# Will this change to a Trainium2 kernel pass its check?

The kernel runs 3 model parts in a row (beit, qwen317, starcoder3) on the 8 cores of one Trainium2 chip. It is written with Tile and Bass and kept as a source tree under src/, which a build step joins into one file. The check builds it, runs it in the instruction-level simulator with the race detector on, and compares the outputs with a reference. The source before the change passes.

## The change

~~~diff
--- a/src/beit/mlp.py
+++ b/src/beit/mlp.py
@@ -58,11 +58,12 @@
 def send(k, x, tiles, ends):
     for w in ends:
         k.nc.gpsimd.wait_ge(k.s.fw[w % 2], 2 * (w // 2) + 2)
-    exchange.scatter(k, x, tiles_of(k, "bgot", tiles), tiles_of(k, "bpart", tiles))
+    exchange.scatter(k, x, tiles_of(k, "bgot" if tiles[0] >= 3 else "blate", tiles), tiles_of(k, "bpart", tiles))
 def leave(k, at, x_in, tiles):
     t, n, o = k.t, at.n, own(k, tiles)
     for x in x_in:
         k.nc.tensor.wait_ge(k.s.got[x], 16)
-    sums = fold(k, n, [tiles_of(k, "bgot", (m,))[:, 0, :] for m in tiles], 8)
+    got = tiles_of(k, "bgot" if tiles[0] >= 3 else "blate", tiles)
+    sums = fold(k, n, [got[:, i, :] for i in range(len(tiles))], 8)
     return residual.add(k, at._replace(n=n + 1), n, sums, "ls_m", o.start, o.stop, t.by[:, o, :])
 
--- a/src/beit/plan.py
+++ b/src/beit/plan.py
@@ -11,14 +11,15 @@
     *stack(arena.BEIT_W, 0, 1, ("bqkv_w", [128, 3, 8, 128], BF), ("bo_w", [128, 1024], BF)),
     *stack(arena.BEIT_W + 8_192, 0, 4, ("bup_w", [128, 8, 512], BF), ("bdown_w", [128, 4, 1024], BF)),
     *stack(arena.ACTS, 0, 0, ("bx", [128, 5, 1024], BF), ("bh0", [128, 8, 640], BF), ("bxn", [128, 2, 1024], BF)),
-    *stack(arena.ACTS, 1, 5, ("bgot_r", [128, 3, 1024], BF)),
+    *stack(arena.ACTS, 1, 2, ("bgot_r", [128, 3, 1024], BF)),
+    *stack(6_144, 4, 7, ("blate", [128, 3, 1024], BF)),
     *stack(arena.ACTS + 6_144, 1, 2, ("bgot_l", [128, 2, 1024], BF)),
     *stack(arena.ACTS + 10_240, 1, 4, ("bhall_r", [128, 384, 8], BF)),
     *stack(arena.ACTS + 16_384, 1, 2, ("bhall_l", [128, 256, 8], BF)),
     *stack(arena.ACTS + 20_480, 1, 1, ("bpts", [128, 2, 640], BF), ("bmix", [128, 128], BF)),
     *stack(arena.ACTS + 24_576, 0, 4, ("bpart_r", [128, 3, 1024], BF)),
     *stack(arena.ACTS + 30_720, 0, 2, ("bpart_l", [128, 2, 1024], BF)),
-    *stack(arena.ACTS + 34_816, 0, 5, ("bxt", [128, 80, 8], F32)),
+    *stack(arena.ACTS + 34_816, 0, 7, ("bxt", [128, 80, 8], F32)),
     *stack(arena.ACTS + 37_376, 0, 4, ("bhs", [128, 80, 8], BF)),
     *stack(arena.ACTS + 38_656, 0, 1, ("bqkv", [128, 5, 384], BF), ("bqkt", [128, 3, 640], BF), ("bpos", [128, 2, 1152], BF), ("bp", [128, 2, 2, 640], BF)),
     *stack(arena.ACTS + 38_656, 2, 4, ("bhr", [128, 2, 512], BF), ("bhidt", [128, 2, 512], BF)),
@@ -51,6 +52,8 @@
     i = VECTORS.index(name)
     return (k.t.bvecf if f32 else k.t.bvec)[:, 8 * i:8 * i + 8]
 def tiles_of(k, name, tiles):
+    if name == "blate":
+        return k.t.blate[:]
     last = tiles[0] >= 3
     whole = getattr(k.t, f"{name}_{'l' if last else 'r'}")[:]
     size = whole.shape[1] // (2 if last else 3)
--- a/src/qwen317/plan.py
+++ b/src/qwen317/plan.py
@@ -15,7 +15,7 @@
            ("qp", [128, 4, 256], BF), ("qpts", [128, 2, 512], BF), ("qmix", [128, 2, 256], BF)),
     *stack(A + 62_720, 0, 3, ("qcg", [128, 2, 3, 128], F32), ("qsg", [128, 2, 3, 128], F32), ("qcs", [128, 2, 2, 64], BF), ("qg", [128, 2, 128], BF)),
     *stack(A + 62_720, 5, 9, ("qrows", [33, 3072], BF)),
-    *stack(6_400, 2, 3, ("qz", [128, 256, 8], BF)),
+    *stack(6_144, 2, 3, ("qz", [128, 256, 8], BF)),
     *stack(A + 42_752, 4, 5, ("qhall", [128, 256, 16], BF)),
     *stack(A + 50_944, 2, 5, ("qhs", [128, 32, 16], BF), ("qzs", [128, 32, 8], BF)),
     *stack(A + 52_480, 2, 6, ("qx", [128, 32, 16], F32)),
--- a/src/schedule.py
+++ b/src/schedule.py
@@ -25,8 +25,8 @@
             at = beit_front(k)
             at, turned = beit_handover(k, at)
             at, *before = qwen_attention(k, at, turned)
-            at, y0 = qwen_mlp(k, at, *before)
-            star_mlp(k, at, y0)
+            at = qwen_mlp(k, at, *before)
+            star_mlp(k, at)
             finish(k)
         with tc.If(nc.sync.partition_id() == 0):
             for i in range(2):
@@ -177,16 +177,13 @@
             if i == h == 0:
                 norm.table(k)
                 at = q_tok.enter_finish(k, at, 1, 14)
-                nc.gpsimd.wait_ge(s.got[14], 16)
-                b_mlp.send(k, 12, (0, 1, 2), [beit_down])
     at = q_mlp.down(k, at._replace(w=w + 2), 0, w + 1, 10)
     q_attn.send(k, 15, 0, (at.w - 2, at.w - 1))
-    at = b_mlp.leave(k, at, (12,), (0, 1, 2))
-    by_done, w = (s.nd, at.dve), at.w
+    nc.gpsimd.wait_ge(s.got[15], 16)
+    b_mlp.send(k, 12, (0, 1, 2), [beit_down])
+    w = at.w
     for h in range(2):
         q_mlp.block(k, w, w, 1, 0, h, 14)
-    at = rows(k, at, t.by[:], t.brows[:], by_done, (by_act, by_act))
-    y0 = (at.n - 2, at.n - 1)
     stream.issue(k, star.loads(k, 2, ((s.pw, 2 * w + 2),)))
     q_mlp.block(k, w + 1, w, 1, 1, 0, 14)
     norm.table(k)
@@ -199,15 +196,16 @@
     at = s_tok.arrive_finish(k, step[0]._replace(w=w + 2), 0, 17)
     stream.issue(k, star.loads(k, 3, ((s.pw, 2 * at.w), (s.got[17], 16))))
     at = q_mlp.down(k, at, 1, w + 1, 11)
+    nc.gpsimd.wait_ge(s.sent[12], 16)
     q_attn.send(k, 16, 1, (at.w - 2, at.w - 1))
     nc.gpsimd.wait_ge(s.pw, 2 * at.w)
     exchange.grant(k, 1)
-    return at, y0
+    return at
 def publish(k, x, y, out, ends):
     for n in ends:
         k.nc.gpsimd.wait_ge(k.s.fn[n % 4], n // 4 + 1)
     exchange.gather_rows(k, x, y[:, :].rearrange("(m r p) f -> m r p f", p=16, r=8), out)
-def star_mlp(k, at, y0):
+def star_mlp(k, at):
     nc, s, t = k.nc, k.s, k.t
     w = at.w
     for h in range(2):
@@ -224,11 +222,12 @@
     nc.gpsimd.wait_ge(s.credit[1], 16)
     at = s_tok.arrive_center(k, at, 1)
     at = s_mlp.down(k, at, 0, 0, turned, 21)
-    nc.gpsimd.wait_ge(s.sent[12], 16)
     at = s_tok.arrive_finish(k, at, 1, 18)
     for i in (1, 2):
         at = s_mlp.down(k, at, 0, i, turned, 21 + i)
-    publish(k, 19, k.y[0], t.brows[:], y0)
+    at = b_mlp.leave(k, at, (12,), (0, 1, 2))
+    at = rows(k, at, t.by[:], t.brows[:], (s.nd, at.dve), (by_act, by_dve))
+    publish(k, 19, k.y[0], t.brows[:], (at.n - 2, at.n - 1))
     at = rows(k, at, t.qy[:], t.qrows[:32, :2048], y1_done, (by_act, by_dve))
     for n in (at.n - 4, at.n - 3):
         nc.scalar.wait_ge(s.fn[n % 4], n // 4 + 1)
--- a/src/starcoder3/plan.py
+++ b/src/starcoder3/plan.py
@@ -5,7 +5,7 @@
 A, Q = arena.ACTS, arena.QWEN_W
 ROWS = [
     *stack(14_848, 0, 9, ("srow", [1, 768], BF)),
-    *stack(6_144, 0, 9, ("pick", [33, 32], BF)),
+    *stack(17_664, 0, 9, ("pick", [33, 32], BF)),
     *stack(Q, 4, 7, ("sup0_w", [128, 16, 768], BF)),
     *stack(arena.BEIT_W + 12_288, 5, 7, ("sup1_w", [128, 8, 768], BF)),
     *stack(Q + 24_576, 6, 7, ("sdown_w", [128, 6, 3072], BF)),
~~~

## Review

In src/schedule.py the diff moves scatter 12 of the Beit tile group (0, 1, 2) later within qwen_mlp, behind send 15, and moves its leave from qwen_mlp to star_mlp. This read opens the hunks at lines 157 to 236: in which order do the gpsimd waits, the sends, the rows calls and the stream loads stand before the change?

~~~text
$ cat -n src/schedule.py | sed -n '157,236p'
157	                for x in (5, 6):
158	                    eng.wait_ge(s.sent[x], 16)
159	        at = q_attn.project(k, at, m, n, 10 + m)
160	    done = (s.pw, 2 * at.w)
161	    at = q_tok.enter_finish(k, at, 0, 13)
162	    n = at.n
163	    at = b_mlp.up(k, at, 2, 4)
164	    b_mlp.activate(k, 4, n, before)
165	    at = mlp_down(k, at, 2, 4, n, 2)
166	    sent = at.w - 1
167	    return q_tok.enter_sum(k, at, 1, 11), done, sent
168	def qwen_mlp(k, at, attention_done, beit_down):
169	    nc, s, t = k.nc, k.s, k.t
170	    stream.issue(k, qwen.loads(k, 4, (s.got[13], 16)))
171	    stream.issue(k, star.loads(k, 0, (attention_done,)))
172	    stream.issue(k, star.loads(k, 1, ((s.got[15], 16),)))
173	    w = at.w
174	    for i in range(2):
175	        for h in range(2):
176	            q_mlp.block(k, w + i, w, 0, i, h, 13)
177	            if i == h == 0:
178	                norm.table(k)
179	                at = q_tok.enter_finish(k, at, 1, 14)
180	                nc.gpsimd.wait_ge(s.got[14], 16)
181	                b_mlp.send(k, 12, (0, 1, 2), [beit_down])
182	    at = q_mlp.down(k, at._replace(w=w + 2), 0, w + 1, 10)
183	    q_attn.send(k, 15, 0, (at.w - 2, at.w - 1))
184	    at = b_mlp.leave(k, at, (12,), (0, 1, 2))
185	    by_done, w = (s.nd, at.dve), at.w
186	    for h in range(2):
187	        q_mlp.block(k, w, w, 1, 0, h, 14)
188	    at = rows(k, at, t.by[:], t.brows[:], by_done, (by_act, by_act))
189	    y0 = (at.n - 2, at.n - 1)
190	    stream.issue(k, star.loads(k, 2, ((s.pw, 2 * w + 2),)))
191	    q_mlp.block(k, w + 1, w, 1, 1, 0, 14)
192	    norm.table(k)
193	    n = at.n
194	    at = s_tok.arrive_sum(k, q_tok.leave(k, at, 0, 15), 0, n)
195	    step = [at]
196	    def center():
197	        step[0] = s_tok.arrive_center(k, step[0], 0)
198	    q_mlp.block(k, w + 1, w, 1, 1, 1, 14, center)
199	    at = s_tok.arrive_finish(k, step[0]._replace(w=w + 2), 0, 17)
200	    stream.issue(k, star.loads(k, 3, ((s.pw, 2 * at.w), (s.got[17], 16))))
201	    at = q_mlp.down(k, at, 1, w + 1, 11)
202	    q_attn.send(k, 16, 1, (at.w - 2, at.w - 1))
203	    nc.gpsimd.wait_ge(s.pw, 2 * at.w)
204	    exchange.grant(k, 1)
205	    return at, y0
206	def publish(k, x, y, out, ends):
207	    for n in ends:
208	        k.nc.gpsimd.wait_ge(k.s.fn[n % 4], n // 4 + 1)
209	    exchange.gather_rows(k, x, y[:, :].rearrange("(m r p) f -> m r p f", p=16, r=8), out)
210	def star_mlp(k, at, y0):
211	    nc, s, t = k.nc, k.s, k.t
212	    w = at.w
213	    for h in range(2):
214	        s_mlp.block(k, w, 0, h, 17)
215	    turned = at.n
216	    at = s_mlp.turn(k, at._replace(w=w + 1), 0, w)
217	    norm.table(k)
218	    n = at.n
219	    at = s_tok.arrive_sum(k, q_tok.leave(k, at, 1, 16), 1, n)
220	    y1_done = (s.fn[n % 4], n // 4 + 1)
221	    for eng in (nc.scalar, nc.vector):
222	        for x in (15, 16):
223	            eng.wait_ge(s.sent[x], 16)
224	    nc.gpsimd.wait_ge(s.credit[1], 16)
225	    at = s_tok.arrive_center(k, at, 1)
226	    at = s_mlp.down(k, at, 0, 0, turned, 21)
227	    nc.gpsimd.wait_ge(s.sent[12], 16)
228	    at = s_tok.arrive_finish(k, at, 1, 18)
229	    for i in (1, 2):
230	        at = s_mlp.down(k, at, 0, i, turned, 21 + i)
231	    publish(k, 19, k.y[0], t.brows[:], y0)
232	    at = rows(k, at, t.qy[:], t.qrows[:32, :2048], y1_done, (by_act, by_dve))
233	    for n in (at.n - 4, at.n - 3):
234	        nc.scalar.wait_ge(s.fn[n % 4], n // 4 + 1)
235	    nc.scalar.copy(t.qrows[:32, 2048:], t.qrows[:32, :1024]).then_inc(s.res2, 1)
236	    publish(k, 20, k.y[1], t.qrows[:32, :2048], range(at.n - 4, at.n))
~~~

The order is shown: send 12 (line 181), send 15 (183), leave (184), rows on brows (188), sent[12] wait (227). The change also adds a tile blate at 6_144 in src/beit/plan.py. Hazards: blate sharing bytes, longer-lived bxt, bup_w or brows being overwritten, lost waits, shifted n counts. Which other tiles with which stage numbers stand in src/beit/plan.py?

~~~text
$ cat -n src/beit/plan.py | sed -n '1,66p'
1	from concourse import bass
2	from src.common import arena
3	from src.common.arena import stack
4	from src.common.stream import by_features, by_rows
5	from src.common.types import BF, F32
6	VECTORS = ("g_a", "b_a", "b_o", "ls_a", "g_m", "b_m", "b_down", "ls_m")
7	ROWS = [
8	    *stack(1_920, 0, 9, ("bvec", [128, 64], BF), ("bvecf", [128, 64], F32), ("lsbo", [128, 8], F32), ("lsbd", [128, 8], F32),
9	           ("mx", [128, 4], F32), ("rs", [128, 4], F32), ("nsum", [128, 48], F32), ("nrstd", [128, 48], F32),
10	           ("bst", [128, 2, 2, 6], F32), ("bmv", [128, 5, 2], F32), ("brs", [128, 5], F32), ("brow", [1, 512], BF)),
11	    *stack(arena.BEIT_W, 0, 1, ("bqkv_w", [128, 3, 8, 128], BF), ("bo_w", [128, 1024], BF)),
12	    *stack(arena.BEIT_W + 8_192, 0, 4, ("bup_w", [128, 8, 512], BF), ("bdown_w", [128, 4, 1024], BF)),
13	    *stack(arena.ACTS, 0, 0, ("bx", [128, 5, 1024], BF), ("bh0", [128, 8, 640], BF), ("bxn", [128, 2, 1024], BF)),
14	    *stack(arena.ACTS, 1, 5, ("bgot_r", [128, 3, 1024], BF)),
15	    *stack(arena.ACTS + 6_144, 1, 2, ("bgot_l", [128, 2, 1024], BF)),
16	    *stack(arena.ACTS + 10_240, 1, 4, ("bhall_r", [128, 384, 8], BF)),
17	    *stack(arena.ACTS + 16_384, 1, 2, ("bhall_l", [128, 256, 8], BF)),
18	    *stack(arena.ACTS + 20_480, 1, 1, ("bpts", [128, 2, 640], BF), ("bmix", [128, 128], BF)),
19	    *stack(arena.ACTS + 24_576, 0, 4, ("bpart_r", [128, 3, 1024], BF)),
20	    *stack(arena.ACTS + 30_720, 0, 2, ("bpart_l", [128, 2, 1024], BF)),
21	    *stack(arena.ACTS + 34_816, 0, 5, ("bxt", [128, 80, 8], F32)),
22	    *stack(arena.ACTS + 37_376, 0, 4, ("bhs", [128, 80, 8], BF)),
23	    *stack(arena.ACTS + 38_656, 0, 1, ("bqkv", [128, 5, 384], BF), ("bqkt", [128, 3, 640], BF), ("bpos", [128, 2, 1152], BF), ("bp", [128, 2, 2, 640], BF)),
24	    *stack(arena.ACTS + 38_656, 2, 4, ("bhr", [128, 2, 512], BF), ("bhidt", [128, 2, 512], BF)),
25	    *stack(arena.ACTS + 56_064, 0, 0, ("bxr", [80, 1024], BF), ("bbias", [1, 384], BF)),
26	    *stack(12_288, 0, 0, ("bbiasf", [128, 384], F32)),
27	    *stack(arena.ACTS + 56_064, 1, 7, ("nx", [128, 512], F32), ("nsq", [128, 512], F32)),
28	    *stack(16_384, 2, 9, ("by", [128, 80, 8], BF)),
29	    *stack(arena.ACTS + 60_160, 5, 9, ("brows", [80, 1024], BF)),
30	]
31	def loads(k, part):
32	    ins, t = k.ins, k.t
33	    x = lambda m: (f"bx{m}", [(t.bx[:, m, :], ins["beit_x"][m * 128:m * 128 + 128, :])], None)
34	    if part == 0:
35	        yield x(0)
36	        yield x(1)
37	        for i, n in enumerate("qkv"):
38	            yield f"bw{n}", [(t.bqkv_w[:, i], ins[f"beit_w_{n}"].rearrange("(p j) n -> p j n", j=8))], None
39	        for m in range(2, 5):
40	            yield x(m)
41	        return
42	    yield "bxr", [(t.bxr[16 * m:16 * m + 16, :], ins["beit_x"][bass.ds(k.pid * 16 + m * 128, 16), :]) for m in range(5)], None
43	    rows = [ins["beit_pos_bias"][e:e + 1, 0:1152] for e in range(2)]
44	    yield "bpos", [(t.bpos[:, e, :], bass.AP(row.tensor, row.offset, [[1, 128], [1, 1152]])) for e, row in enumerate(rows)], None
45	    yield "bo_w", [(t.bo_w[:], ins["beit_w_o"][:, :])], None
46	def mlp_loads(k):
47	    ins, t = k.ins, k.t
48	    yield "bup_w", by_features(t.bup_w, ins["beit_w_up"], 0), None
49	    yield "bdown_w", by_rows(t.bdown_w, ins["beit_w_down"], 1024), None
50	def vec(k, name, f32=True):
51	    i = VECTORS.index(name)
52	    return (k.t.bvecf if f32 else k.t.bvec)[:, 8 * i:8 * i + 8]
53	def tiles_of(k, name, tiles):
54	    last = tiles[0] >= 3
55	    whole = getattr(k.t, f"{name}_{'l' if last else 'r'}")[:]
56	    size = whole.shape[1] // (2 if last else 3)
57	    a = tiles[0] - 3 * last
58	    return whole[:, a * size:(a + len(tiles)) * size, :]
~~~

In src/beit/plan.py blate takes bytes 6_144 to 12_288 per partition (3 x 1024 x 2) at stages 4 to 7, by ends at 16_384 + 80 x 8 x 2 = 17_664, and bgot_r, which ends at stage 5 in the listing, ends at stage 2 after the change. Which stack rows in all of src/ put other tiles into those low bytes or at 17_664, and which stages do they name?

~~~text
$ grep -rnE 'stack\(|^[A-Z_, ]+ = |^ {8,}.*\("[a-z0-9_]+", \[' src
src/main.py:2:ALL = ("core_a", "core_b", "hbm")
src/starcoder3/config.py:1:TILES = 2
src/starcoder3/config.py:2:WIDTH, HIDDEN, CHUNKS = 3072, 768, 24
src/starcoder3/config.py:3:EPS = 1
src/starcoder3/plan.py:5:A, Q = arena.ACTS, arena.QWEN_W
src/starcoder3/plan.py:6:ROWS = [
src/starcoder3/plan.py:7:    *stack(14_848, 0, 9, ("srow", [1, 768], BF)),
src/starcoder3/plan.py:8:    *stack(6_144, 0, 9, ("pick", [33, 32], BF)),
src/starcoder3/plan.py:9:    *stack(Q, 4, 7, ("sup0_w", [128, 16, 768], BF)),
src/starcoder3/plan.py:10:    *stack(arena.BEIT_W + 12_288, 5, 7, ("sup1_w", [128, 8, 768], BF)),
src/starcoder3/plan.py:11:    *stack(Q + 24_576, 6, 7, ("sdown_w", [128, 6, 3072], BF)),
src/starcoder3/plan.py:12:    *stack(A + 10_240, 5, 6, ("shall0", [128, 128, 24], BF)),
src/starcoder3/plan.py:13:    *stack(A + 24_576, 5, 7, ("shall1", [128, 128, 24], BF)),
src/starcoder3/plan.py:14:    *stack(A + 37_376, 5, 7, ("sx", [128, 32, 24], F32), ("shs", [128, 32, 24], BF)),
src/starcoder3/plan.py:15:    *stack(Q + 86_016, 6, 7, ("shr", [128, 2, 768], BF)),
src/starcoder3/plan.py:16:    *stack(A, 7, 7, ("spart", [128, 2, 3072], BF), ("shidt", [128, 2, 768], BF)),
src/starcoder3/plan.py:17:    *stack(A + 42_752, 7, 7, ("srows", [16, 6, 1024], BF)),
src/starcoder3/plan.py:18:    *stack(Q + 73_728, 7, 7, ("sgot", [128, 2, 3072], BF)),
src/starcoder3/plan.py:19:    *stack(arena.BEIT_W, 7, 7, *((f"sout{i}", [128, 1024], BF) for i in range(6))),
src/starcoder3/plan.py:21:UNDER_OUT = ("qact", "qhr", "qhidt", "bqkv_w", "bo_w", "bup_w", "bdown_w", "sup1_w")
src/qwen317/config.py:1:TILES = 2
src/qwen317/config.py:2:HEADS, DIM = 2, 128
src/qwen317/config.py:3:WIDTH, HIDDEN = 2048, 768
src/qwen317/config.py:4:SCALE = 0.088388348
src/qwen317/config.py:5:EPS = 0
src/qwen317/plan.py:5:VECTORS = ("qwen317_g_a", "qwen317_g_m", "starcoder3_g_m", "starcoder3_b_m")
src/qwen317/plan.py:6:STARTS = (0, 16, 32, 56, 80)
src/qwen317/plan.py:7:A = arena.ACTS
src/qwen317/plan.py:8:ROWS = [
src/qwen317/plan.py:9:    *stack(4_096, 0, 9, ("qvec", [128, 80], BF), ("qvecf", [128, 80], F32), ("qms", [128, 2, 3], F32), ("qy", [128, 32, 16], BF)),
src/qwen317/plan.py:10:    *stack(arena.QWEN_W, 0, 3, ("qqkv_w", [128, 16, 512], BF), ("qo_w", [128, 2, 2048], BF)),
src/qwen317/plan.py:11:    *stack(arena.QWEN_W + 24_576, 0, 5, ("qgu_w", [128, 2, 16, 768], BF)),
src/qwen317/plan.py:12:    *stack(arena.QWEN_W + 73_728, 4, 5, ("qdown_w", [128, 6, 2048], BF)),
src/qwen317/plan.py:13:    *stack(arena.QWEN_W + 73_728, 2, 3, ("qn", [128, 2, 3, 128], F32), ("qsw", [128, 2, 3, 128], F32), ("qrot", [128, 2, 384], BF),
src/qwen317/plan.py:14:           ("qjunk", [128, 2, 3, 128], BF), ("qv", [128, 2, 3, 128], F32), ("qkt", [128, 3, 256], BF), ("qval", [128, 2, 128], BF),
src/qwen317/plan.py:15:           ("qp", [128, 4, 256], BF), ("qpts", [128, 2, 512], BF), ("qmix", [128, 2, 256], BF)),
src/qwen317/plan.py:16:    *stack(A + 62_720, 0, 3, ("qcg", [128, 2, 3, 128], F32), ("qsg", [128, 2, 3, 128], F32), ("qcs", [128, 2, 2, 64], BF), ("qg", [128, 2, 128], BF)),
src/qwen317/plan.py:17:    *stack(A + 62_720, 5, 9, ("qrows", [33, 3072], BF)),
src/qwen317/plan.py:18:    *stack(6_400, 2, 3, ("qz", [128, 256, 8], BF)),
src/qwen317/plan.py:19:    *stack(A + 42_752, 4, 5, ("qhall", [128, 256, 16], BF)),
(91 lines in all)
~~~

That list was cut at 40 of 91 lines: it showed pick and qz in the low bytes, and shall1 (stages 5 to 7) on the bytes of bpart_r at arena.ACTS + 24_576, but not the rest of src/qwen317/plan.py or src/common. Which rows complete the low bytes and the A rows, and which lines define stack and the stage check?

~~~text
$ grep -rnE 'stack\([0-9A]|def stack|arena\.[a-z]+|^(ACTS|BEIT_W|QWEN_W)|ROWS' src
src/starcoder3/plan.py:6:ROWS = [
src/starcoder3/plan.py:7:    *stack(14_848, 0, 9, ("srow", [1, 768], BF)),
src/starcoder3/plan.py:8:    *stack(6_144, 0, 9, ("pick", [33, 32], BF)),
src/starcoder3/plan.py:12:    *stack(A + 10_240, 5, 6, ("shall0", [128, 128, 24], BF)),
src/starcoder3/plan.py:13:    *stack(A + 24_576, 5, 7, ("shall1", [128, 128, 24], BF)),
src/starcoder3/plan.py:14:    *stack(A + 37_376, 5, 7, ("sx", [128, 32, 24], F32), ("shs", [128, 32, 24], BF)),
src/starcoder3/plan.py:16:    *stack(A, 7, 7, ("spart", [128, 2, 3072], BF), ("shidt", [128, 2, 768], BF)),
src/starcoder3/plan.py:17:    *stack(A + 42_752, 7, 7, ("srows", [16, 6, 1024], BF)),
src/qwen317/plan.py:8:ROWS = [
src/qwen317/plan.py:9:    *stack(4_096, 0, 9, ("qvec", [128, 80], BF), ("qvecf", [128, 80], F32), ("qms", [128, 2, 3], F32), ("qy", [128, 32, 16], BF)),
src/qwen317/plan.py:16:    *stack(A + 62_720, 0, 3, ("qcg", [128, 2, 3, 128], F32), ("qsg", [128, 2, 3, 128], F32), ("qcs", [128, 2, 2, 64], BF), ("qg", [128, 2, 128], BF)),
src/qwen317/plan.py:17:    *stack(A + 62_720, 5, 9, ("qrows", [33, 3072], BF)),
src/qwen317/plan.py:18:    *stack(6_400, 2, 3, ("qz", [128, 256, 8], BF)),
src/qwen317/plan.py:19:    *stack(A + 42_752, 4, 5, ("qhall", [128, 256, 16], BF)),
src/qwen317/plan.py:20:    *stack(A + 50_944, 2, 5, ("qhs", [128, 32, 16], BF), ("qzs", [128, 32, 8], BF)),
src/qwen317/plan.py:21:    *stack(A + 52_480, 2, 6, ("qx", [128, 32, 16], F32)),
src/qwen317/plan.py:22:    *stack(A + 16_384, 3, 6, ("qgot", [128, 2, 2048], BF)),
src/qwen317/plan.py:23:    *stack(A + 30_720, 3, 6, ("qpart0", [128, 2048], BF)),
src/qwen317/plan.py:24:    *stack(A + 6_144, 3, 6, ("qpart1", [128, 2048], BF)),
src/schedule.py:16:        t = arena.place(nc, base, consts.ROWS + beit.ROWS + qwen.ROWS + star.ROWS)
src/common/arena.py:5:def stack(offset, born, dies, *items):
src/common/consts.py:3:ROWS = stack(
src/common/consts.py:6:) + stack(13_824, 0, 9, ("zeros", [128, 512], BF))
src/beit/plan.py:7:ROWS = [
src/beit/plan.py:8:    *stack(1_920, 0, 9, ("bvec", [128, 64], BF), ("bvecf", [128, 64], F32), ("lsbo", [128, 8], F32), ("lsbd", [128, 8], F32),
src/beit/plan.py:26:    *stack(12_288, 0, 0, ("bbiasf", [128, 384], F32)),
src/beit/plan.py:28:    *stack(16_384, 2, 9, ("by", [128, 80, 8], BF)),
~~~

The list shows these low rows: qvec from 4_096, qz, pick, zeros at 13_824, srow at 14_848, by at 16_384; the list gave src/common/arena.py:5 as the definition of stack. Where does arena.ACTS begin relative to pick at 17_664 + 64, and does the stage check order bytes at run time or only refuse an overlap?

~~~text
$ cat -n src/common/arena.py | sed -n '1,60p'
1	from types import SimpleNamespace
2	from src.common.types import BF, F32
3	SBUF = 212_640
4	FIXED, BEIT_W, ACTS, QWEN_W = 0, 18_432, 43_008, 113_664
5	def stack(offset, born, dies, *items):
6	    rows = []
7	    for name, shape, dtype in items:
8	        size = 4 if dtype is F32 else 2
9	        for d in shape[1:]:
10	            size *= d
11	        rows.append((name, shape, dtype, offset, -(-size // 32) * 32, born, dies))
12	        offset += -(-size // 32) * 32
13	    return rows
14	def check(rows):
15	    for i, (name, _, _, at, size, born, dies) in enumerate(rows):
16	        assert at + size <= SBUF, (name, at + size)
17	        for other, _, _, at2, size2, born2, dies2 in rows[:i]:
18	            assert name != other and (at + size <= at2 or at2 + size2 <= at or dies < born2 or dies2 < born), (name, other)
19	def place(nc, base, rows):
20	    check(rows)
21	    return SimpleNamespace(**{name: nc.alloc_sbuf_tensor_at(name, shape, dtype, offset=base + at) for name, shape, dtype, at, *_ in rows})
22	def wide(k, w):
23	    return k.psum[:, w % 2 * 1024:w % 2 * 1024 + 1024]
24	def narrow(k, n):
25	    b = 4 + n % 4
26	    return k.psum[:, b * 512:b * 512 + 512]
27	def narrow16(k, n):
28	    return narrow(k, n).bitcast(BF)
~~~

place calls check, which asserts the SBUF limit, distinct names, and bytes or stages that do not overlap, and then allocates; it orders nothing at run time. pick, moved to 17_664, ends at 17_728, below BEIT_W at 18_432 and ACTS at 43_008, and the plan is accepted on paper. Real order between the readers of qz and the remote writes into blate must come from semaphores. How do scatter, gather, grant and got or sent work in src/common/exchange.py?

~~~text
$ grep -rnE '.*' src/common/exchange.py
1:def scatter(k, x, out, in_):
2:    return k.nc.gpsimd.remote_dma_broadcast_einops(
3:        out, in_, remote_sem=k.s.got[x], local_sem=k.s.sent[x], rearrange="R (S p) m f -> S (R p) m f", sizes={"p": 16})
4:def gather(k, x, out, in_):
5:    return k.nc.gpsimd.remote_dma_broadcast_einops(
6:        out, in_, remote_sem=k.s.got[x], local_sem=k.s.sent[x], repeat="R p m f -> S p m R f")
7:def gather_rows(k, x, out, in_):
8:    return k.nc.gpsimd.remote_dma_broadcast_einops(
9:        out, in_, remote_sem=k.s.got[x], local_sem=k.s.sent[x], repeat="R (m p) f -> S m R p f", sizes={"p": 16})
10:def gather_tokens(k, x, out, in_):
11:    return k.nc.gpsimd.remote_dma_broadcast_einops(
12:        out, in_, remote_sem=k.s.got[x], local_sem=k.s.sent[x], repeat="R p f -> S (R p) f")
13:def grant(k, c):
14:    return k.nc.gpsimd.remote_sem_update_broadcast(remote_sem=k.s.credit[c], local_sem=k.s.credit_sent[c])
~~~

exchange.scatter and gather issue on gpsimd with got[x] at the receiver and sent[x] at the sender; grant is a separate gpsimd broadcast to credit[c]. So ordering between cores rests on got, sent and credit. Which lines of src/ read or write qz, bxt, bpart, bgot, by, pick, shall1 and the sent, got and credit semaphores that bear on scatter 12?

~~~text
$ grep -rnE 't\.(qz|bxt|by|pick|qhall|brows)\b|bpart|bgot|shall|s\.(sent|got|credit)\[|getattr|grant\(|\bfold\(|def rows' src
src/starcoder3/tokens.py:22:    exchange.gather(k, x, spread((t.shall0, t.shall1)[m][:]), t.shs[:, own, :].rearrange("p (m t) c -> p m (t c)", t=16))
src/starcoder3/tokens.py:29:            nc.tensor.wait_ge(s.got[x_in], 16)
src/starcoder3/tokens.py:36:                nc.tensor.matmul(bank, t.pick[:, 16 * m:16 * m + 16], t.qrows[:, cols], start=True, stop=False)
src/starcoder3/tokens.py:41:    exchange.gather_tokens(k, x_out, getattr(t, f"sout{3 * m + i}")[:], t.srows[:, 3 * m + i, :])
src/starcoder3/mlp.py:12:        nc.tensor.wait_ge(s.got[x], 16)
src/starcoder3/mlp.py:15:    accumulate(k, bank, lambda j: (t.shall0, t.shall1)[m][:, :, j], lambda j: up_weight(k, j, cols), 24, t.srow[:, cols]).then_inc(s.pw, 1)
src/starcoder3/plan.py:12:    *stack(A + 10_240, 5, 6, ("shall0", [128, 128, 24], BF)),
src/starcoder3/plan.py:13:    *stack(A + 24_576, 5, 7, ("shall1", [128, 128, 24], BF)),
src/qwen317/tokens.py:9:    exchange.gather(k, x, spread(t.qz[:]), t.qzs[:].rearrange("p (m t) c -> p m (t c)", t=16))
src/qwen317/tokens.py:15:    nc.tensor.wait_ge(s.got[x], 16)
src/qwen317/tokens.py:16:    sums = fold(k, n, [t.qgot[:, m, :]], 16)
src/qwen317/tokens.py:27:    exchange.gather(k, x, spread(t.qhall[:])[:, m:m + 1], t.qhs[:, own, :].rearrange("p (m t) c -> p m (t c)", t=16))
src/qwen317/tokens.py:32:    nc.tensor.wait_ge(s.got[x_in], 16)
src/qwen317/tokens.py:33:    sums = fold(k, n, [t.qgot[:, m, :]], 16)
src/qwen317/mlp.py:11:        nc.tensor.wait_ge(s.got[x], 16)
src/qwen317/mlp.py:14:    left, right = lambda j: t.qhall[:, m * 128:m * 128 + 128, j], lambda j: t.qgu_w[:, i, j, cols]
src/qwen317/mlp.py:33:    nc.scalar.wait_ge(s.sent[sent], 16)
src/qwen317/mlp.py:34:    nc.vector.wait_ge(s.sent[sent], 16)
src/qwen317/qkv.py:7:    nc.tensor.wait_ge(s.got[x], 16)
src/qwen317/qkv.py:10:    accumulate(k, wide(k, w)[:, :512], lambda j: t.qz[:, m * 128:m * 128 + 128, j], lambda j: t.qqkv_w[:, j, :], 8).then_inc(s.pw, 2)
src/schedule.py:20:        done |= {(k.s.got[21], 16): [getattr(t, n)[:] for n in star.UNDER_OUT]}
src/schedule.py:21:        done |= {(k.s.got[19 + i], 16): [k.y[i][:, :]] for i in range(2)}
src/schedule.py:22:        done |= {(k.s.got[27 + i], 16): [getattr(t, f"sout{i}")[:]] for i in range(6)}
src/schedule.py:36:                    nc.sync.dma_start(outs[2][128 * m:128 * m + 128, 1024 * i:1024 * i + 1024], getattr(t, f"sout{3 * m + i}")[:])
src/schedule.py:41:            nc.gpsimd.wait_ge(s.sent[x], 16)
src/schedule.py:66:    stream.issue(k, qwen.loads(k, 1, (s.got[3], 16)))
src/schedule.py:67:    stream.issue(k, qwen.loads(k, 2, (s.got[8], 16)))
src/schedule.py:76:    exchange.grant(k, 0)
src/schedule.py:77:    nc.gpsimd.wait_ge(s.credit[0], 16)
src/schedule.py:113:    y = t.by[:, 48:, :]
src/schedule.py:158:                    eng.wait_ge(s.sent[x], 16)
src/schedule.py:170:    stream.issue(k, qwen.loads(k, 4, (s.got[13], 16)))
src/schedule.py:172:    stream.issue(k, star.loads(k, 1, ((s.got[15], 16),)))
src/schedule.py:180:                nc.gpsimd.wait_ge(s.got[14], 16)
src/schedule.py:188:    at = rows(k, at, t.by[:], t.brows[:], by_done, (by_act, by_act))
src/schedule.py:200:    stream.issue(k, star.loads(k, 3, ((s.pw, 2 * at.w), (s.got[17], 16))))
src/schedule.py:204:    exchange.grant(k, 1)
src/schedule.py:223:            eng.wait_ge(s.sent[x], 16)
src/schedule.py:224:    nc.gpsimd.wait_ge(s.credit[1], 16)
src/schedule.py:227:    nc.gpsimd.wait_ge(s.sent[12], 16)
(78 lines in all)
~~~

qz is written at qwen317/tokens.py:9 and read at qkv.py:10 on the tensor path before the attention ends; shall1 is written by gather at starcoder3/tokens.py:22, and bxt and by readers partly remain cut off. A hazard left: the PSUM banks and the n, nd and fn counts of leave. Where are fold, residual.add, rows, by_act and by_dve defined?

~~~text
$ grep -rnE 'def (rows|fold|add|by_act|by_dve|arrive_[a-z]+|leave|down|drain|turn|free)\b|s\.(fn|nd)\b|dve=|credit|ls_m' src
src/starcoder3/tokens.py:7:def arrive_sum(k, at, m, n):
src/starcoder3/tokens.py:10:    nc.gpsimd.wait_ge(s.fn[n % 4], n // 4 + 1)
src/starcoder3/tokens.py:12:    nc.vector.tensor_copy(t.sx[:, own, :16], t.qy[:, own, :]).then_inc(s.nd, 1)
src/starcoder3/tokens.py:14:    return norm.ln_sum(k, at._replace(dve=at.dve + 1), t.sx[:, own, :])
src/starcoder3/tokens.py:15:def arrive_center(k, at, m):
src/starcoder3/tokens.py:17:def arrive_finish(k, at, m, x):
src/starcoder3/tokens.py:21:    nc.gpsimd.wait_ge(s.nd, at.dve)
src/starcoder3/tokens.py:24:def leave(k, at, m, i, x_in, x_out):
src/starcoder3/mlp.py:18:def turn(k, at, m, made):
src/starcoder3/mlp.py:22:    by_dve(k, k.t.shidt[:, m, :], narrow16(k, n)[:, :768], (k.s.pn, n + 1), k.s.fn[n % 4])
src/starcoder3/mlp.py:24:def down(k, at, m, i, turned, x):
src/starcoder3/mlp.py:27:    nc.tensor.wait_ge(s.fn[turned % 4], turned // 4 + 1)
src/qwen317/tokens.py:8:    nc.gpsimd.wait_ge(s.nd, at.dve)
src/qwen317/tokens.py:10:    nc.vector.tensor_copy(t.qx[:].rearrange("p t (h j) -> p t h j", h=2), y.unsqueeze(2).to_broadcast([128, 32, 2, 8])).then_inc(s.nd, 1)
src/qwen317/tokens.py:11:    return at._replace(dve=at.dve + 1)
src/qwen317/tokens.py:17:    nc.vector.wait_ge(s.nd, at.dve)
src/qwen317/tokens.py:19:    nc.vector.tensor_tensor(t.qx[:, own, :], t.qx[:, own, :], sums, op=OP.add).then_inc(s.fn[n % 4], 1)
src/qwen317/tokens.py:20:    nc.vector.wait_ge(s.fn[n % 4], n // 4 + 1)
src/qwen317/tokens.py:26:    nc.gpsimd.wait_ge(s.nd, at.dve)
src/qwen317/tokens.py:29:def leave(k, at, m, x_in):
src/qwen317/tokens.py:35:    nc.vector.tensor_tensor(t.qy[:, own, :], t.qx[:, own, :], sums, op=OP.add).then_inc(s.fn[n % 4], 1)
src/qwen317/tokens.py:36:    nc.vector.wait_ge(s.fn[n % 4], n // 4 + 1)
src/qwen317/mlp.py:26:def down(k, at, m, made, sent):
src/qwen317/mlp.py:30:    by_dve(k, t.qhidt[:, m, :], narrow16(k, n)[:, :768], (s.pn, n + 1), s.fn[n % 4])
src/qwen317/mlp.py:32:    nc.tensor.wait_ge(s.fn[n % 4], n // 4 + 1)
src/qwen317/attention.py:12:    nc.tensor.wait_ge(s.fn[turned % 4], turned // 4 + 1)
src/qwen317/attention.py:27:    nc.tensor.wait_ge(s.fn[n % 4], n // 4)
src/qwen317/attention.py:34:    by_act(k, t.qpts[:, m, :256 * b], bank[:, :256 * b], (s.pn, n + 1), s.fn[n % 4])
src/qwen317/attention.py:36:    nc.tensor.wait_ge(s.fn[n % 4], n // 4 + 1)
src/qwen317/attention.py:42:    by_act(k, t.qmix[:, m, :], narrow(k, n + 1)[:, :256], (s.pn, n + 2), s.fn[(n + 1) % 4])
src/qwen317/attention.py:47:    nc.tensor.wait_ge(s.fn[mixed % 4], mixed // 4 + 1)
src/qwen317/qkv.py:37:def turn(k, at, m):
src/qwen317/qkv.py:41:    by_act(k, k.t.qkt[:, :, m * 128:m * 128 + 128], narrow16(k, n)[:, :384].rearrange("p (h q) -> p h q", h=3), (k.s.pn, n + 1), k.s.fn[n % 4])
src/schedule.py:43:        nc.gpsimd.wait_ge(s.credit_sent[c], 16)
src/schedule.py:77:    nc.gpsimd.wait_ge(s.credit[0], 16)
src/schedule.py:185:    by_done, w = (s.nd, at.dve), at.w
src/schedule.py:208:        k.nc.gpsimd.wait_ge(k.s.fn[n % 4], n // 4 + 1)
src/schedule.py:220:    y1_done = (s.fn[n % 4], n // 4 + 1)
src/schedule.py:224:    nc.gpsimd.wait_ge(s.credit[1], 16)
src/schedule.py:234:        nc.scalar.wait_ge(s.fn[n % 4], n // 4 + 1)
(125 lines in all)
~~~

The hits show star and Qwen counts, with arrive_finish waiting on nd on gpsimd and down on fn, but the cut list did not reach src/common or the Beit files, so fold and residual.add are still open. Which waits, increments and banks do fold, rows and by_act carry in src/common?

~~~text
$ grep -rnE 'def |wait_ge|then_inc|at\._replace|bxt|bvecf' src/common
src/common/norm.py:4:def table(k):
src/common/norm.py:6:def block(tile, t, c):
src/common/norm.py:8:def across(k, n, step, t):
src/common/norm.py:10:    nc.tensor.wait_ge(s.fn[n % 4], n // 4)
src/common/norm.py:11:    nc.tensor.wait_ge(s.nd, step)
src/common/norm.py:12:    nc.tensor.matmul(narrow(k, n)[:, :t], k.t.ones[:], k.t.nsum[:, :t], start=True, stop=True).then_inc(s.pn, 1)
src/common/norm.py:13:def rstd(k, at, n, t, d, eps):
src/common/norm.py:16:    nc.scalar.wait_ge(s.pn, n + 1)
src/common/norm.py:17:    nc.scalar.activation(r, narrow(k, n)[:, :t], AF.Ln, bias=k.t.eps[:, eps:eps + 1], scale=1.0 / d).then_inc(s.fn[n % 4], 1)
src/common/norm.py:18:    nc.scalar.wait_ge(s.fn[n % 4], n // 4 + 1)
src/common/norm.py:19:    nc.scalar.activation(r, r, AF.Exp, scale=-0.5).then_inc(s.na, 1)
src/common/norm.py:20:def ln_sum(k, at, x):
src/common/norm.py:22:    nc.vector.wait_ge(s.nd, at.dve)
src/common/norm.py:23:    nc.vector.tensor_reduce(k.t.nsum[:, :x.shape[1]], x, axis=AX.X, op=OP.add).then_inc(s.nd, 1)
src/common/norm.py:24:    return at._replace(dve=at.dve + 1)
src/common/norm.py:25:def ln_center(k, at, x, d):
src/common/norm.py:30:    nc.vector.wait_ge(s.pn, n + 1)
src/common/norm.py:31:    nc.vector.scalar_tensor_tensor(cent, wide(narrow(k, n)[:, :t], c), -1.0 / d, x, op0=OP.mult, op1=OP.add).then_inc(s.fn[n % 4], 1)
src/common/norm.py:32:    nc.vector.wait_ge(s.fn[n % 4], n // 4 + 1)
src/common/norm.py:33:    nc.vector.tensor_tensor(sq, cent, cent, op=OP.mult).then_inc(s.nd, 1)
src/common/norm.py:34:    nc.vector.wait_ge(s.nd, q + 1)
src/common/norm.py:35:    nc.vector.tensor_reduce(k.t.nsum[:, :t], sq, axis=AX.X, op=OP.add).then_inc(s.nd, 1)
src/common/norm.py:36:    return at._replace(n=n + 1, dve=q + 2)
src/common/norm.py:37:def ln_finish(k, at, g, b, d, eps, out):
src/common/norm.py:42:    nc.vector.wait_ge(s.nd, q)
src/common/norm.py:43:    nc.vector.tensor_tensor(sq, cent, long(g, t), op=OP.mult).then_inc(s.nd, 1)
src/common/norm.py:45:    nc.vector.wait_ge(s.na, at.norm + 1)
src/common/norm.py:46:    nc.vector.wait_ge(s.nd, q + 1)
src/common/norm.py:47:    nc.vector.tensor_tensor(sq, sq, wide(k.t.nrstd[:, :t], c), op=OP.mult).then_inc(s.nd, 1)
src/common/norm.py:48:    nc.vector.wait_ge(s.nd, q + 2)
src/common/norm.py:49:    nc.vector.tensor_tensor(out, sq, long(b, t), op=OP.add).then_inc(s.nd, 1)
src/common/norm.py:50:    return at._replace(n=n + 1, norm=at.norm + 1, dve=q + 3)
src/common/norm.py:51:def rms_sum(k, at, x):
src/common/norm.py:55:    nc.vector.wait_ge(s.nd, q)
src/common/norm.py:56:    nc.vector.tensor_tensor(sq, x, x, op=OP.mult).then_inc(s.nd, 1)
src/common/norm.py:57:    nc.vector.wait_ge(s.nd, q + 1)
src/common/norm.py:58:    nc.vector.tensor_reduce(k.t.nsum[:, :t], sq, axis=AX.X, op=OP.add).then_inc(s.nd, 1)
src/common/norm.py:59:    return at._replace(dve=q + 2)
src/common/norm.py:60:def rms_finish(k, at, x, g, d, eps, out):
src/common/norm.py:66:        nc.vector.tensor_tensor(xg, x, long(g, t), op=OP.mult).then_inc(s.nd, 1)
(117 lines in all)
~~~

src/common/norm.py showed fn on banks n % 4 and nd in vector order, with across waiting on fn for its bank, but the list broke off at norm.py:66, and fold and residual.add stay open. Where are they, which lines handle sums, bxt and pick, and which other Beit line touches the moved operands?

~~~text
$ grep -rnE 'sums|def (fold|add|rows|by_act|by_dve)\b|bxt|t\.pick|beit_down|by_done' src
src/starcoder3/tokens.py:36:                nc.tensor.matmul(bank, t.pick[:, 16 * m:16 * m + 16], t.qrows[:, cols], start=True, stop=False)
src/qwen317/tokens.py:16:    sums = fold(k, n, [t.qgot[:, m, :]], 16)
src/qwen317/tokens.py:19:    nc.vector.tensor_tensor(t.qx[:, own, :], t.qx[:, own, :], sums, op=OP.add).then_inc(s.fn[n % 4], 1)
src/qwen317/tokens.py:33:    sums = fold(k, n, [t.qgot[:, m, :]], 16)
src/qwen317/tokens.py:35:    nc.vector.tensor_tensor(t.qy[:, own, :], t.qx[:, own, :], sums, op=OP.add).then_inc(s.fn[n % 4], 1)
src/schedule.py:168:def qwen_mlp(k, at, attention_done, beit_down):
src/schedule.py:181:                b_mlp.send(k, 12, (0, 1, 2), [beit_down])
src/schedule.py:185:    by_done, w = (s.nd, at.dve), at.w
src/schedule.py:188:    at = rows(k, at, t.by[:], t.brows[:], by_done, (by_act, by_act))
src/common/evac.py:1:def by_act(k, out, bank, full, free):
src/common/evac.py:4:def by_dve(k, out, bank, full, free):
src/common/rows.py:2:def rows(k, at, y, out, ready, copies):
src/common/consts.py:21:    nc.vector.memset(t.pick[32:33, :], 1.0)
src/common/consts.py:29:        nc.vector.tensor_copy(t.pick[:32, :], t.ident[:32, :32])
src/common/matmul.py:19:def fold(k, n, parts, chunks):
src/common/matmul.py:21:    sums = narrow(k, n)[:, :16 * len(parts) * chunks].rearrange("p (t c) -> p t c", c=chunks)
src/common/matmul.py:26:            last = nc.tensor.matmul(sums[:, 16 * i:16 * i + 16, c], part[:, h * 1024 + j:h * 1024 + 1024:8], k.t.sel[:], start=True, stop=True)
src/common/matmul.py:28:    return sums
src/beit/mlp.py:15:    sums = fold(k, n, [tiles_of(k, "bgot", (m,))[:, 0, :] for m in tiles], 8)
src/beit/mlp.py:16:    at = residual.add(k, at._replace(n=n + 1), n, sums, "ls_a", o.start, o.stop, t.bxt[:, o, :])
src/beit/mlp.py:17:    return norm.ln_sum(k, at, t.bxt[:, o, :])
src/beit/mlp.py:19:    return norm.ln_center(k, at, k.t.bxt[:, own(k, tiles), :], 1024)
src/beit/mlp.py:66:    sums = fold(k, n, [tiles_of(k, "bgot", (m,))[:, 0, :] for m in tiles], 8)
src/beit/mlp.py:67:    return residual.add(k, at._replace(n=n + 1), n, sums, "ls_m", o.start, o.stop, t.by[:, o, :])
src/beit/plan.py:21:    *stack(arena.ACTS + 34_816, 0, 5, ("bxt", [128, 80, 8], F32)),
src/beit/residual.py:18:        nc.vector.tensor_tensor(t.bxt[:, a:b, :], bank, long(t.lsbo[:], b - a), op=OP.add).then_inc(s.fn[n % 4], 1)
src/beit/residual.py:22:def add(k, at, n, sums, scale, a, b, out):
src/beit/residual.py:27:    nc.vector.tensor_tensor(late, sums, long(vec(k, scale), b - a), op=OP.mult).then_inc(s.fn[n % 4], 1)
src/beit/residual.py:29:    nc.vector.tensor_tensor(out, t.bxt[:, a:b, :], late, op=OP.add).then_inc(s.nd, 1)
src/beit/residual.py:34:    nc.vector.tensor_tensor(t.bxt[:, a:b, :], t.bxt[:, a:b, :], long(t.lsbd[:], b - a), op=OP.add).then_inc(s.nd, 1)
~~~

fold is at src/common/matmul.py:19 and add at src/beit/residual.py:22, which writes a scratch named late, then adds bxt into out. The diff keeps bxt to stage 7 for this. Which waits order the scratch with the norm work now ahead of it on the vector engine, and what counts does add return?

~~~text
$ cat -n src/beit/residual.py | sed -n '1,36p'
1	from src.beit.plan import vec
2	from src.common.arena import narrow
3	from src.common.stream import landed
4	from src.common.types import OP
5	from src.common.vectors import long
6	def start(k, at):
7	    nc, s, t = k.nc, k.s, k.t
8	    landed(k, nc.tensor, "bxr")
9	    for i, (a, b) in enumerate(((0, 48), (48, 80))):
10	        n = at.n + i
11	        bank = narrow(k, n)[:, :8 * (b - a)].rearrange("p (t j) -> p t j", j=8)
12	        nc.tensor.wait_ge(s.fn[n % 4], n // 4)
13	        for j in range(8):
14	            last = nc.tensor.matmul(bank[:, :, j], t.bxr[:, j::8], t.ident[:80, a:b], start=True, stop=True)
15	        last.then_inc(s.pn, 1)
16	        nc.vector.wait_ge(s.pn, n + 1)
17	        nc.vector.wait_ge(s.cd, 11)
18	        nc.vector.tensor_tensor(t.bxt[:, a:b, :], bank, long(t.lsbo[:], b - a), op=OP.add).then_inc(s.fn[n % 4], 1)
19	    for n in (at.n, at.n + 1):
20	        nc.vector.wait_ge(s.fn[n % 4], n // 4 + 1)
21	    return at._replace(n=at.n + 2)
22	def add(k, at, n, sums, scale, a, b, out):
23	    nc, s, t, q = k.nc, k.s, k.t, at.dve
24	    late = t.nx[:, :8 * (b - a)].rearrange("p (t j) -> p t j", j=8)
25	    nc.vector.wait_ge(s.nd, q)
26	    nc.vector.wait_ge(s.pn, n + 1)
27	    nc.vector.tensor_tensor(late, sums, long(vec(k, scale), b - a), op=OP.mult).then_inc(s.fn[n % 4], 1)
28	    nc.vector.wait_ge(s.fn[n % 4], n // 4 + 1)
29	    nc.vector.tensor_tensor(out, t.bxt[:, a:b, :], late, op=OP.add).then_inc(s.nd, 1)
30	    return at._replace(dve=q + 1)
31	def add_bias(k, at, a, b):
32	    nc, s, t = k.nc, k.s, k.t
33	    nc.vector.wait_ge(s.nd, at.dve)
34	    nc.vector.tensor_tensor(t.bxt[:, a:b, :], t.bxt[:, a:b, :], long(t.lsbd[:], b - a), op=OP.add).then_inc(s.nd, 1)
35	    return at._replace(dve=at.dve + 1)
~~~

src/common/rows.py:2 and src/common/matmul.py:19 remain unread, and the bank hazard of the moved leave and rows rests on their waits. Which waits on fn, ready and full stand before the matmuls and the copies in rows, fold, by_act and by_dve, and in what engine order?

~~~text
$ grep -rnE 's\.fn|\*ready|\*full|ready|full|free|copies|def (rows|fold|by_)|transpose|matmul\(|pn' src/common
src/common/norm.py:10:    nc.tensor.wait_ge(s.fn[n % 4], n // 4)
src/common/norm.py:12:    nc.tensor.matmul(narrow(k, n)[:, :t], k.t.ones[:], k.t.nsum[:, :t], start=True, stop=True).then_inc(s.pn, 1)
src/common/norm.py:16:    nc.scalar.wait_ge(s.pn, n + 1)
src/common/norm.py:17:    nc.scalar.activation(r, narrow(k, n)[:, :t], AF.Ln, bias=k.t.eps[:, eps:eps + 1], scale=1.0 / d).then_inc(s.fn[n % 4], 1)
src/common/norm.py:18:    nc.scalar.wait_ge(s.fn[n % 4], n // 4 + 1)
src/common/norm.py:30:    nc.vector.wait_ge(s.pn, n + 1)
src/common/norm.py:31:    nc.vector.scalar_tensor_tensor(cent, wide(narrow(k, n)[:, :t], c), -1.0 / d, x, op0=OP.mult, op1=OP.add).then_inc(s.fn[n % 4], 1)
src/common/norm.py:32:    nc.vector.wait_ge(s.fn[n % 4], n // 4 + 1)
src/common/warm.py:4:    nc.tensor.wait_ge(s.fn[n % 4], n // 4)
src/common/warm.py:6:        nc.tensor.matmul(narrow(k, n), k.t.ident[:], k.t.zeros[:], start=True, stop=True)
src/common/stream.py:18:def by_features(dst, w, h):
src/common/stream.py:21:def by_rows(dst, w, cols):
src/common/evac.py:1:def by_act(k, out, bank, full, free):
src/common/evac.py:2:    k.nc.scalar.wait_ge(*full)
src/common/evac.py:3:    k.nc.scalar.copy(out, bank).then_inc(free, 1)
src/common/evac.py:4:def by_dve(k, out, bank, full, free):
src/common/evac.py:5:    k.nc.vector.wait_ge(*full)
src/common/evac.py:6:    k.nc.vector.tensor_copy(out, bank).then_inc(free, 1)
src/common/rows.py:2:def rows(k, at, y, out, ready, copies):
src/common/rows.py:5:    nc.tensor.wait_ge(*ready)
src/common/rows.py:8:        nc.tensor.wait_ge(s.fn[n % 4], n // 4)
src/common/rows.py:10:            last = nc.tensor.matmul(narrow(k, n)[:t, j::8], y[:, :, h * 8 + j], k.t.ident[:, 64 * half:64 * half + 64], start=True, stop=True)
src/common/rows.py:11:        last.then_inc(s.pn, 1)
src/common/rows.py:12:        copies[i % 2](k, out[:, i * 512:i * 512 + 512], narrow(k, n)[:t, :], (s.pn, n + 1), s.fn[n % 4])
src/common/matmul.py:5:        last = nc.tensor.matmul(out, left(j), right(j), start=j == 0, stop=j == n - 1 and row is None)
src/common/matmul.py:7:        last = nc.tensor.matmul(out, k.t.one[:], row, start=False, stop=True)
src/common/matmul.py:11:        k.nc.tensor.matmul(out, left(j), right(j), start=j == 0, stop=False)
src/common/matmul.py:15:    nc.tensor.wait_ge(s.fn[n % 4], n // 4)
src/common/matmul.py:17:        last = nc.tensor.transpose(bank[:, i * 128:i * 128 + 128], rows[:, i * 128:i * 128 + 128], k.t.ident[:])
src/common/matmul.py:18:    last.then_inc(s.pn, 1)
src/common/matmul.py:19:def fold(k, n, parts, chunks):
src/common/matmul.py:22:    nc.tensor.wait_ge(s.fn[n % 4], n // 4)
src/common/matmul.py:26:            last = nc.tensor.matmul(sums[:, 16 * i:16 * i + 16, c], part[:, h * 1024 + j:h * 1024 + 1024:8], k.t.sel[:], start=True, stop=True)
src/common/matmul.py:27:    last.then_inc(s.pn, 1)
src/common/sems.py:8:        pw=one("pw"), pn=one("pn"),
~~~

fold, rows and start each wait on fn[n % 4] before their matmuls (matmul.py:22, rows.py:8, residual.py:12), and add waits on nd before it writes nx and returns dve + 1 with w untouched. Still unread are the body of starcoder3/mlp.py down and the exact waits inside q_attn.send. Does the check find an order missing in the changed kernel?

## Verdict

1. The change receives scatter 12 in blate (6_144 to 12_288), sends it after got[15], and moves leave and rows behind the three star down calls for m = 0.
2. Placement: pick ends at 17_728, below BEIT_W 18_432; qz dies at stage 3, blate is born at 4; bxt ends at ACTS + 37_376, where sx begins. arena.check accepts these rows.
3. qz against remote writes to blate: qz is read at qkv.py:10 on the tensor path. A peer's got[15] needs this core's send 15, which follows its Qwen down, later on the tensor engine. That send waits on those counts is likely, from its arguments at line 183. Removed got[14]: a wait on got[15] stands in its place, and send 15 comes after gather 14 in gpsimd program order.
4. bpart_r against shall1, the heaviest risk: before, peers passed leave (got[12]) before their grant. Now sent[12] is waited for on gpsimd before grant 1, and gather 18 follows credit[1]. A core grants only after its own source was read, so this closes.
5. Banks and counts: fold and rows wait on fn[n % 4]; add waits on nd before reusing nx; rows waits on the new nd; publish 19 waits on both new fn counts.
6. Deadlock: send 15 precedes send 12, and sent[12] needs no later instruction, so no cycle was found.
7. Open: the body of star down was not read; leave follows it and uses narrow banks, so the risk is weighed as small.

Forecast: passes.

## The check

~~~text
tile_stack_beit_qwen317_starcoder3.py: 33 modules, 1318 lines
Relative error of output 0 in the simulator: 3.371e-03
Relative error of output 1 in the simulator: 4.970e-03
Relative error of output 2 in the simulator: 5.536e-03
1 passed
~~~

## What the pass rests on

The check found no missing order: it passed, with relative errors up to 5.536e-03. The wait on sent[12] stands before grant 1, and shall1 lies on bpart_r. Is this wait the one place in the changed src/schedule.py that names sent[12], and which ids do the loops over sent at lines 41 and 158 cover?

~~~text
$ grep -rnE 'sent\[|for x in|grant\(|credit|q_attn.send|arrive_finish|b_mlp.(send|leave)' src/schedule.py
39:    for x in range(33):
41:            nc.gpsimd.wait_ge(s.sent[x], 16)
43:        nc.gpsimd.wait_ge(s.credit_sent[c], 16)
76:    exchange.grant(k, 0)
77:    nc.gpsimd.wait_ge(s.credit[0], 16)
109:        b_mlp.send(k, 5 + i, (m,), (at.w - 1,))
116:    at = b_mlp.leave(k, at, (5, 6), last)
157:                for x in (5, 6):
158:                    eng.wait_ge(s.sent[x], 16)
181:    q_attn.send(k, 15, 0, (at.w - 2, at.w - 1))
183:    b_mlp.send(k, 12, (0, 1, 2), [beit_down])
196:    at = s_tok.arrive_finish(k, step[0]._replace(w=w + 2), 0, 17)
199:    nc.gpsimd.wait_ge(s.sent[12], 16)
200:    q_attn.send(k, 16, 1, (at.w - 2, at.w - 1))
202:    exchange.grant(k, 1)
220:        for x in (15, 16):
221:            eng.wait_ge(s.sent[x], 16)
222:    nc.gpsimd.wait_ge(s.credit[1], 16)
225:    at = s_tok.arrive_finish(k, at, 1, 18)
228:    at = b_mlp.leave(k, at, (12,), (0, 1, 2))
~~~

The list shows sent[12] named once, at line 199, three lines before grant 1 at line 202; the loop from line 39 waits on sent again, but which ids pass its line 40 was not shown. With line 199 removed, does gather 18 into shall1 reach bytes that scatter 12 may still be reading from bpart_r?

Line 199 holds gpsimd until scatter 12 has finished reading bpart_r, before grant 1 tells the other cores that they may send gather 18. Gather 18 writes shall1, which lies on the same bytes at ACTS + 24_576. The leave that used to wait on got[12] before the grant now stands after it at line 228. Without line 199, nothing that was read orders the source reads of scatter 12 before a peer's write into shall1, so the race detector should name a data race.

~~~diff
--- a/src/schedule.py
+++ b/src/schedule.py
@@ -196,7 +196,6 @@
     at = s_tok.arrive_finish(k, step[0]._replace(w=w + 2), 0, 17)
     stream.issue(k, star.loads(k, 3, ((s.pw, 2 * at.w), (s.got[17], 16))))
     at = q_mlp.down(k, at, 1, w + 1, 11)
-    nc.gpsimd.wait_ge(s.sent[12], 16)
     q_attn.send(k, 16, 1, (at.w - 2, at.w - 1))
     nc.gpsimd.wait_ge(s.pw, 2 * at.w)
     exchange.grant(k, 1)
~~~

Data race: the race detector likely reports RaceCondition between the read of bpart_r by scatter 12 and the write of shall1 by gather 18.

~~~text
tile_stack_beit_qwen317_starcoder3.py: 33 modules, 1317 lines
E   concourse.bass_interp.WorkerRaceCondition: Worker process crashed during simulation: 1 (exit code 1), 2 (exit code 1), 3 (exit code 1), 4 (exit code 1), 5 (exit code 1), 6 (exit code 1), 7 (exit code 1), 8 (exit code 1)
E   Worker 1 raised bass_rust.RaceCondition: Multi-core race on timed_kernel/shall1_185: prior op issued by core 0, current op issued by core 0 (detected on core 0)
E   WRITE(timed_kernel/shall1_185) without proper synchronization with prior op READ(timed_kernel/bpart_r_128) that updates sent12 to 16, but this WRITE only waited on sent12 >= 0. The prior op reads the source of core 0's remote-DMA group 14: 8 of 8 directions arrived; core 0 semaphore 152: arrival value 6, this WRITE is ordered after 0; core 3 semaphore 152: arrival value 6, this WRITE is ordered after 0; core 2 semaphore 152: arrival value 6, this WRITE is ordered after 0; core 7 semaphore 152: arrival value 6, this WRITE is ordered after 0; core 1 semaphore 152: arrival value 6, this WRITE is ordered after 0; core 4 semaphore 152: arrival value 6, this WRITE is ordered after 0; core 5 semaphore 152: arrival value 6, this WRITE is ordered after 0; core 6 semaphore 152: arrival value 6, this WRITE is ordered after 0 (semaphore values counted in increments since the start of the program).
E   Prior Instruction I-2193 :  PL RemoteDMABroadcastHostgenTriggerAnt wait:S[fw0]>=26 out=[dt.bfloat16@timed_kernel/blate_122_set:[[3072, 128], [1, 3072]]] in=[dt.bfloat16@timed_kernel/bpart_r_128_set:[[3072, 128], [1, 3072]]] contiguous_bytes=6144 remote_sem=152 remote_sem_name=got12 local_sem_update=SyncUpdate(sync_type='semaphore', id=196, ant_name='sent12', update_mode='sem-add-imm', update_value=16, update_reg=None) src_stride_d=4194304 src_stride_i=262144 src_stride_j=0 dst_stride_s=4194304 dst_stride_i=262144 dst_stride_j=0 dim_i=16 dim_j=1 dst_shared=False cce=0 cce_dtype=0 replica_group_size=8 port_peer_only=False  layer=timed_kernel
E   Current Instruction I-2629 :  PL RemoteDMABroadcastHostgenTriggerAnt wait:S[nd]>=43 out=[dt.bfloat16@timed_kernel/shall1_185_set:[[3072, 128], [1, 3072]]] in=[dt.bfloat16@timed_kernel/shs_187_set+384:[[768, 128], [1, 384]]] contiguous_bytes=768 remote_sem=158 remote_sem_name=got18 local_sem_update=SyncUpdate(sync_type='semaphore', id=202, ant_name='sent18', update_mode='sem-add-imm', update_value=16, update_reg=None) src_stride_d=0 src_stride_i=262144 src_stride_j=0 dst_stride_s=768 dst_stride_i=262144 dst_stride_j=0 dim_i=128 dim_j=1 dst_shared=False cce=0 cce_dtype=0 replica_group_size=8 port_peer_only=False  layer=timed_kernel
E   Prior READ AP: PhysicalAccessPattern(ap=[[3072, 16], [1, 3072]], offset=0, dtype=dt.bfloat16, dynamic_ap_info=None, memref='timed_kernel/bpart_r_128', memsetref='timed_kernel/bpart_r_128_set', shape_register=None, bass_ap=None)
E   Current WRITE AP: PhysicalAccessPattern(ap=[[3072, 128], [1, 384]], offset=0, dtype=dt.bfloat16, dynamic_ap_info=None, memref='timed_kernel/shall1_185', memsetref='timed_kernel/shall1_185_set', shape_register=None, bass_ap=None)
E   Shadow view of prior READ:507
E   Shadow view of current WRITE:1387
E   Prior Instruction Traceback:
E     File "test_sim_stack_beit_qwen317_starcoder3.py", line 1161, in test_tile_stack_beit_qwen317_starcoder3
E       _rtest()
E     File "test_sim_stack_beit_qwen317_starcoder3.py", line 867, in test_tile_stack_beit_qwen317_starcoder3
E       _ret = tile_stack_beit_qwen317_starcoder3_kernel(tc, ins, outs)
E     File "src/main.py:14, in tile_stack_beit_qwen317_starcoder3_kernel
E       schedule__run(tc, ins, outs)
E     File "src/schedule.py:28, in schedule__run
E       at = schedule__qwen_mlp(k, at, *before)
E     File "src/schedule.py:183, in schedule__qwen_mlp
E       beit_mlp__send(k, 12, (0, 1, 2), [beit_down])
E     File "src/beit/mlp.py:61, in beit_mlp__send
E       common_exchange__scatter(k, x, beit_plan__tiles_of(k, "bgot" if tiles[0] >= 3 else "blate", tiles), beit_plan__tiles_of(k, "bpart", tiles))
E     File "src/common/exchange.py:2, in common_exchange__scatter
E       return k.nc.gpsimd.remote_dma_broadcast_einops(
E     File "concourse/bass.py", line 830, in remote_dma_broadcast_einops
E   Current Instruction Traceback:
E     File "test_sim_stack_beit_qwen317_starcoder3.py", line 1161, in test_tile_stack_beit_qwen317_starcoder3
E       _rtest()
E     File "test_sim_stack_beit_qwen317_starcoder3.py", line 867, in test_tile_stack_beit_qwen317_starcoder3
E       _ret = tile_stack_beit_qwen317_starcoder3_kernel(tc, ins, outs)
E     File "src/main.py:14, in tile_stack_beit_qwen317_starcoder3_kernel
E       schedule__run(tc, ins, outs)
E     File "src/schedule.py:29, in schedule__run
E       schedule__star_mlp(k, at)
E     File "src/schedule.py:224, in schedule__star_mlp
E       at = starcoder3_tokens__arrive_finish(k, at, 1, 18)
E     File "src/starcoder3/tokens.py:22, in starcoder3_tokens__arrive_finish
E       common_exchange__gather(k, x, qwen317_tokens__spread((t.shall0, t.shall1)[m][:]), t.shs[:, own, :].rearrange("p (m t) c -> p m (t c)", t=16))
E     File "src/common/exchange.py:5, in common_exchange__gather
...
E     File "concourse/bass.py", line 830, in remote_dma_broadcast_einops
E   caused by RuntimeError: in instruction I-2629: OpDebugInfo(OpDebugInfoData { op_name: None, tensorizer_id: None, filename: Some("tile_stack_beit_qwen317_starcoder3.py"), lineno: Some(245), bass_funcname: Some("common_exchange__gather"), kernel_name: Some("test_tile_stack_beit_qwen317_starcoder3:timed_kernel"), 
E   (The other workers' errors are in this exception's `raised`, and on stderr.)
1 failed
~~~

## Why

In src/beit/plan.py and src/starcoder3/plan.py, bpart_r and shall1 share the bytes at ACTS + 24_576. Scatter 12 reads bpart_r and gather 18 writes shall1. In the changed src/schedule.py, gpsimd waits on sent[12] at line 199, before grant 1 and gather 18, while leave, with its wait on got[12], now stands after both. The kernel passed with that wait; with it removed, worker 1 raised RaceCondition: core 0's write of shall1 was ordered after neither sent12 nor any listed got12 arrival. The runs do not isolate whether the wait's place before the grant matters, nor the parts played by blate, bxt and got[15]. In both passing versions a gpsimd wait on sent[12] stood before the core's own gather 18, and in the changed one before grant 1 too; the changed version without that wait failed.

Read before the verdict: src/schedule.py:157-236, src/beit/plan.py:1-66, src/common/arena.py:1-60, src/beit/residual.py:1-36.
